# Will this change to a Trainium2 kernel pass its check?

The kernel runs 4 model parts in a row (aimv2, gmlpb, mamba370, rnnt) on the 8 cores of one Trainium2 chip. It is written with Tile and Bass and kept as a source tree under src/, which a build step joins into one file. The check builds it, runs it in the instruction-level simulator with the race detector on, and compares the outputs with a reference. The source before the change passes.

## The change

~~~diff
--- a/src/aimv2/front.py
+++ b/src/aimv2/front.py
@@ -126,5 +126,5 @@
             flips = [lambda sec, n=n, step=step: step(sec, self.s[n][:, 0:FREE], self.cs[n]) for n, step in enumerate(own)]
             self.rounds(SPLIT, ROWS + 2, Filler(flips))
 SPLIT = 8
-LAG = 3
+LAG = 2
 
--- a/src/common/section.py
+++ b/src/common/section.py
@@ -12,7 +12,7 @@
         self.lane = env.sections % LANES
         self.eng, self.sem, self.count = {}, {}, {}
         self.seen = {}
-        self.cells, self.whole = [], {}
+        self.cells, self.whole, self.of_tile = [], {}, {}
         self.done = {}
     def engine(self, e):
         if e not in self.eng:
@@ -38,33 +38,42 @@
             for (_, e), (n, tile) in last.items():
                 self.done.setdefault((self.sem[e], n), []).append(tile)
         return self.guard.__exit__(*error)
+    def _new(self, tile, bank, whole):
+        c = Cell(tile, bank)
+        self.cells.append(c)
+        self.of_tile.setdefault(id(tile), []).append(c)
+        if whole:
+            self.whole[id(tile)] = c
+        return c
     def part(self, tile):
-        self.cells.append(Cell(tile))
-        return self.cells[-1]
+        return self._new(tile, False, False)
     def parts(self, tile, n):
         return [self.part(tile) for _ in range(n)]
+    def bank_part(self, tile):
+        return self._new(tile, True, False)
     def cell(self, tile):
-        return self._one(tile, False)
+        return self.whole.get(id(tile)) or self._new(tile, False, True)
     def bank(self, tile):
-        return self._one(tile, True)
-    def bank_part(self, tile):
-        self.cells.append(Cell(tile, bank=True))
-        return self.cells[-1]
-    def _one(self, tile, bank):
-        if id(tile) not in self.whole:
-            self.cells.append(Cell(tile, bank))
-            self.whole[id(tile)] = self.cells[-1]
-        return self.whole[id(tile)]
+        return self.whole.get(id(tile)) or self._new(tile, True, True)
+    def _kin(self, cells):
+        for c in cells:
+            whole = self.whole.get(id(c.tile))
+            if c is whole:
+                yield from self.of_tile[id(c.tile)]
+            else:
+                yield c
+                if whole:
+                    yield whole
     def _wait(self, e, other, count):
         if self.seen.get((e, other), 0) < count:
             self.eng[e].wait_ge(self.sem[other], count)
             self.seen[e, other] = count
     def _waits(self, e, reads, writes):
         need = {}
-        for c in (*reads, *writes):
+        for c in self._kin((*reads, *writes)):
             if c.wrote and (c.wrote[0] != e or e != "pe"):
                 need[c.wrote[0]] = max(need.get(c.wrote[0], 0), c.wrote[1])
-        for c in (*writes, *(c for c in reads if c.bank)):
+        for c in self._kin((*writes, *(c for c in reads if c.bank))):
             for other, n in c.readers.items():
                 if other != e:
                     need[other] = max(need.get(other, 0), n)
--- a/src/common/stream.py
+++ b/src/common/stream.py
@@ -8,18 +8,39 @@
     def __init__(self, env):
         self.env = env
         self.sems = [env.tc.alloc_semaphore(f"load{n}") for n in range(RING)]
+        self.slots = [[env.tc.alloc_semaphore(f"piece{turn}{n}") for n in range(FLIGHT)] for turn in range(2)]
         self.count, self.gate = 0, None
     def hold(self, gate):
         self.gate = gate
+    def _begin(self, done):
+        section = self.env.tc.tile_critical(name=f"load{self.count}", done=done)
+        gate, self.count, self.gate = self.gate, self.count + 1, None
+        return section, gate
     def load(self, tile, *pairs):
-        env, sync, sem = self.env, self.env.nc.sync, self.sems[self.count % RING]
-        with env.tc.tile_critical(name=f"load{self.count}", done={(sem, 16 * len(pairs)): [tile]}):
-            if self.gate is not None:
-                sync.wait_ge(self.gate.sem, 1)
+        sync, sem = self.env.nc.sync, self.sems[self.count % RING]
+        section, gate = self._begin({(sem, 16 * len(pairs)): [tile]})
+        with section:
+            if gate is not None:
+                sync.wait_ge(gate.sem, 1)
             for out, in_ in pairs:
                 sync.dma_start(out=out, in_=in_).then_inc(sem, 16)
-        self.count, self.gate = self.count + 1, None
-        return tile
+    def load_gently(self, tile, pairs, flight=None):
+        sync, slots = self.env.nc.sync, self.slots[self.count % 2][: flight or FLIGHT]
+        counts = [len(range(n, len(pairs), len(slots))) for n in range(len(slots))]
+        section, gate = self._begin({(sem, 16 * n): [tile] for sem, n in zip(slots, counts) if n})
+        with section:
+            if gate is not None:
+                sync.wait_ge(gate.sem, 1)
+            for n, (out, in_) in enumerate(pairs):
+                sem, before = slots[n % len(slots)], n // len(slots)
+                if before:
+                    sync.wait_ge(sem, 16 * before)
+                sync.dma_start(out=out, in_=in_).then_inc(sem, 16)
+FLIGHT = 3
+def pieces(out, src, n):
+    k = out.shape[1]
+    edges = [k * i // n for i in range(n + 1)]
+    return [(out[:, lo:hi], src[:, lo:hi]) for lo, hi in zip(edges, edges[1:])]
 def tiles(ap, p=128):
     return ap.rearrange("(k p) m -> p k m", p=p)
 
--- a/src/gmlpb/weights.py
+++ b/src/gmlpb/weights.py
@@ -1,7 +1,7 @@
 from src.common import tokens
 from src.common.env import ALU, AXIS_X, BF16, F32
 from src.common.pe import flips, product
-from src.common.stream import tiles
+from src.common.stream import pieces, tiles
 from src.common.vectors import Columns, rows_of
 from src.gmlpb.config import DIM, FT, HALF, K, OWN, TOKENS, U, WIDE
 TILES = TOKENS // 128
@@ -17,7 +17,7 @@
     src = tiles(env.ins["gmlpb_w_in0"][:])
     if name == "out":
         w = env.keep("g.wout", [OWN, U, DIM], BF16)
-        env.stream.load(w, (w[:], tiles(env.ins["gmlpb_w_out0"][:], OWN)))
+        env.stream.load_gently(w, pieces(w[:], tiles(env.ins["gmlpb_w_out0"][:], OWN), 4))
     else:
         lo = {"side": HALF, "main": 0}[name]
         w = env.keep("g.w" + name, [128, K, HALF], BF16)
--- a/src/mamba370/config.py
+++ b/src/mamba370/config.py
@@ -6,7 +6,6 @@
 UT = VT + 2
 INNER = 2048
 KJ = HALF // 128
-KO = INNER // 128
 T = TOKENS // 128
 TAPS = 4
 OWN = 64
--- a/src/mamba370/leave.py
+++ b/src/mamba370/leave.py
@@ -2,21 +2,20 @@
 from src.common.norms import rstd_wide
 from src.common.pe import flips, matmul
 from src.common.section import Section
-from src.mamba370.config import DIM, INNER, KJ, KO, OWN
+from src.mamba370.config import DIM, INNER, KJ, OWN
 NJ = DIM // 128
 def tile(env, sec, j, f):
-    wo, got, ps, n = env["m.wo"], env[f"m.got{f}"], env.banks[1 + j // KJ], KO // 2
+    wo, got, ps = env[f"m.wo{f}"], env[f"m.got{f}"], env.banks[1 + j // KJ]
     out = ps[:, OWN * (j % KJ) : OWN * (j % KJ + 1)]
-    rows = [wo[(2 * r + f) // n][:, (2 * r + f) % n, 128 * j : 128 * (j + 1)] for r in range(8)]
-    calls = [matmul(out, rows[r], got[:, r, :], j % KJ + f + r == 0, f == 1 and r == 7, check=False) for r in range(8)]
-    sec.pe([sec.cell(got), *(sec.cell(w) for w in wo)], [sec.bank(ps)], calls)
+    calls = [matmul(out, wo[:, r, 128 * j : 128 * (j + 1)], got[:, r, :], j % KJ + f + r == 0, f == 1 and r == 7, check=False) for r in range(8)]
+    sec.pe([sec.cell(got), sec.cell(wo)], [sec.bank(ps)], calls)
 def add(env, sec, half):
     rstd, x, y, ps = env["m.rstd"], env["g.yT"], env["m.yT"], env.banks[1 + half]
     t = env.tile("m.t", [128, KJ, OWN], F32)
     cols = ps[:, 0 : KJ * OWN].rearrange("p (j t) -> p j t", j=KJ)
     sec.do("dve", [sec.bank(ps), sec.cell(rstd)], [sec.cell(t)], "tensor_tensor", out=t[:], in0=cols, in1=rstd[:].unsqueeze(1).to_broadcast([128, KJ, OWN]), op=ALU.mult)
     sec.do("dve", [sec.cell(t), sec.cell(x)], [sec.cell(y)], "tensor_tensor", out=y[:, KJ * half : KJ * (half + 1), :], in0=t[:], in1=x[:, :, 0:OWN], op=ALU.add)
-def project(env, gate):
+def project(env, gate, late):
     ones = env["c.ones"]
     env.keep("m.yT", [128, NJ, OWN], BF16)
     rstd = env.keep("m.rstd", [128, OWN], F32)
@@ -25,6 +24,9 @@
         for f in range(2):
             got, sq = env[f"m.got{f}"], env.tile("m.sq", [128, 8, OWN], BF16)
             sec.do("dve", [sec.cell(got)], [sec.cell(sq)], "tensor_tensor", out=sq[:], in0=got[:], in1=got[:], op=ALU.mult)
+            if f == 0:
+                for step in late:
+                    step(sec)
             tile(env, sec, 0, f)
             sec.pe([sec.cell(sq), sec.cell(ones)], [bank], [matmul(ps[:, 0:OWN], ones[:], sq[:, r, :], f + r == 0, f == 1 and r == 7) for r in range(8)])
             if f:
--- a/src/mamba370/plan.py
+++ b/src/mamba370/plan.py
@@ -1,5 +1,5 @@
 from src.common.arena import Buf
-from src.mamba370.config import DIM, KJ, KO, OWN, OWN_HEADS, PACK, T, TAPS, TOKENS, UT, VAL, VT
+from src.mamba370.config import DIM, KJ, OWN, OWN_HEADS, PACK, T, TAPS, TOKENS, UT, VAL, VT
 UCOLS = UT * 128
 BUFS = [
     Buf("m.wz", 2 * KJ * VAL * 2, "a.f2", "g.pos"),
@@ -10,8 +10,8 @@
     Buf("m.wze", KJ * VAL * 2, "a.down", "m.ssm"),
     Buf("m.wue", KJ * UCOLS * 2, "a.down", "m.ssm"),
     Buf("m.wdte", KJ * OWN_HEADS * 2, "a.down", "m.ssm"),
-    Buf("m.wo0", KO // 2 * DIM * 2, "a.down", "r.rec"),
-    Buf("m.wo1", KO // 2 * DIM * 2, "g.out", "r.rec"),
+    Buf("m.wo0", 8 * DIM * 2, "a.down", "r.rec"),
+    Buf("m.wo1", 8 * DIM * 2, "g.out", "r.rec"),
     Buf("m.cols", 64 * 4, "a.f0", "m.out"),
     Buf("m.cols.raw", 256, "a.f0", "a.f3"),
     Buf("m.conv", UT * TAPS * 256, "a.f2", "m.ssm"),
--- a/src/mamba370/weights.py
+++ b/src/mamba370/weights.py
@@ -1,9 +1,9 @@
 from concourse import bass
 from src.common.env import ACT, ALU, BF16, F32
 from src.common.pe import matmul
-from src.common.stream import tiles
+from src.common.stream import pieces, tiles
 from src.common.vectors import Columns, rows_of
-from src.mamba370.config import DIM, KJ, KO, OWN_HEADS, T, TAPS, UT, VAL, VT
+from src.mamba370.config import DIM, KJ, OWN_HEADS, T, TAPS, UT, VAL, VT
 FOLDED = (("m.wu", "m.wue", UT * 128), ("m.wz", "m.wze", VAL), ("m.wdt", "m.wdte", OWN_HEADS))
 def vectors(env):
     nc, ins, pid = env.nc, env.ins, env.pid
@@ -35,11 +35,13 @@
         w = env.keep(key, [128, 2 * KJ, n], BF16)
         env.stream.load(w, (w[:], tiles(ins["mamba370_" + name][:])))
     env.keep("m.conv", [128, UT, TAPS, 128], BF16)
-def load_out(env, half):
-    n = KO // 2
-    w = env.tile(f"m.wo{half}", [128, n, DIM], BF16)
-    env.stream.load(w, (w[:], tiles(env.ins["mamba370_w_o"][128 * n * half : 128 * n * (half + 1)])))
-    env.kept.setdefault("m.wo", []).append(w)
+def load_out(env, f):
+    w = env.keep(f"m.wo{f}", [128, 8, DIM], BF16)
+    src = env.ins["mamba370_w_o"][:].rearrange("(r f p) m -> f p r m", f=VT, p=128)[f]
+    if f:
+        env.stream.load_gently(w, pieces(w[:], src, 8))
+    else:
+        env.stream.load(w, (w[:], src))
 def diagonals(env):
     vec, table, ident = env["m.vec"], env["m.cols"], env["c.ident"]
     half, out = env.keep("m.halfg", [128, 2 * KJ], F32), env["m.conv"]
@@ -71,11 +73,9 @@
         for f in range(VT):
             sec.do("dve", [bank, sec.cell(ident)], [sec.cell(skips)], "tensor_scalar", out=skips[:, f, :], in0=ident[:], scalar1=ps[:, f : f + 1], scalar2=None, op0=ALU.mult)
     return [step]
-def gain(env, half):
-    table, g, n = env["m.cols"], env["m.vec"]["g_o"], KO // 2
-    wo = env["m.wo"][half]
-    def step(sec, k):
-        col = g[:, n * half + k : n * half + k + 1]
-        sec.do("dve", [sec.cell(table)], [sec.part(wo)], "tensor_scalar", out=wo[:, k, :], in0=wo[:, k, :], scalar1=col, scalar2=None, op0=ALU.mult)
-    return [lambda sec, k=k: step(sec, k) for k in range(n)]
+def gain(env, f):
+    table, g, wo = env["m.cols"], env["m.vec"]["g_o"], env[f"m.wo{f}"]
+    def step(sec, r):
+        sec.do("dve", [sec.cell(table)], [sec.part(wo)], "tensor_scalar", out=wo[:, r, :], in0=wo[:, r, :], scalar1=g[:, VT * r + f : VT * r + f + 1], scalar2=None, op0=ALU.mult)
+    return [lambda sec, r=r: step(sec, r) for r in range(8)]
 
--- a/src/rnnt/weights.py
+++ b/src/rnnt/weights.py
@@ -1,6 +1,6 @@
 from src.common.env import BF16
 from src.common.pe import flips
-from src.common.stream import tiles
+from src.common.stream import pieces, tiles
 from src.common.vectors import Columns, rows_of
 from src.rnnt.config import DIM, GATES, K, SEQS, U, UP
 BIAS = {"b_in": (0, GATES), "b_mup": (GATES, UP), "b_mdown": (GATES + UP, DIM), "b_o": (GATES + UP + DIM, DIM)}
@@ -23,5 +23,5 @@
     shapes = {"w_in": ("r.win", K, GATES), "w_back": ("r.wback", K, GATES), "w_o": ("r.wo", K, DIM), "w_mup": ("r.wup", K, UP), "w_mdown": ("r.wdown", U, DIM)}
     key, k, m = shapes[name]
     t = env.keep(key, [128, k, m], BF16)
-    env.stream.load(t, (t[:], tiles(env.ins["rnnt_" + name][:])))
+    env.stream.load_gently(t, pieces(t[:], tiles(env.ins["rnnt_" + name][:]), 8 if k > K else 4), 2 if name in ("w_mup", "w_mdown") else None)
 
--- a/src/schedule.py
+++ b/src/schedule.py
@@ -34,9 +34,9 @@
     norms.constants(env)
     consts.upper(env, 512)
     embed.columns(env)
-    loads.rows(env, 0, 4)
+    loads.rows(env, 0, 3)
     loads.qkv(env)
-    loads.rows(env, 4, 10)
+    loads.rows(env, 3, 10)
     loads.wo(env)
     loads.gate_up(env, 0, 0)
     loads.gate_up(env, 0, 1)
@@ -120,9 +120,9 @@
     for name in ("w_back", "w_in", "w_o"):
         rnnt_weights.load(env, name)
     gated.send(env["m.prod1"][:])
-    run_steps(env, "states", states + recur.opening(env) + mamba_weights.gain(env, 1), 3)
+    run_steps(env, "states", states + recur.opening(env), 3)
     arrived = Gate(env, "gated")
-    leave.project(env, arrived)
+    leave.project(env, arrived, mamba_weights.gain(env, 1))
     env.stream.hold(arrived)
     for name in ("w_mup", "w_mdown"):
         rnnt_weights.load(env, name)
~~~

## Review

The diff rewrites Stream.load, adds load_gently with two sets of three semaphores named piece, and selects the set by self.count % 2. What do RING, the allocation of the load semaphores and the rest of src/common/stream.py say about how a semaphore is reused by later loads?

~~~text
$ cat -n src/common/stream.py | sed -n '1,40p'
1	RING = 12
2	class Gate:
3	    def __init__(self, env, name):
4	        self.sem = env.tc.alloc_semaphore(f"gate_{name}")
5	    def open(self, sec, engine):
6	        sec.engine(engine).nop().then_inc(self.sem, 1)
7	class Stream:
8	    def __init__(self, env):
9	        self.env = env
10	        self.sems = [env.tc.alloc_semaphore(f"load{n}") for n in range(RING)]
11	        self.count, self.gate = 0, None
12	    def hold(self, gate):
13	        self.gate = gate
14	    def load(self, tile, *pairs):
15	        env, sync, sem = self.env, self.env.nc.sync, self.sems[self.count % RING]
16	        with env.tc.tile_critical(name=f"load{self.count}", done={(sem, 16 * len(pairs)): [tile]}):
17	            if self.gate is not None:
18	                sync.wait_ge(self.gate.sem, 1)
19	            for out, in_ in pairs:
20	                sync.dma_start(out=out, in_=in_).then_inc(sem, 16)
21	        self.count, self.gate = self.count + 1, None
22	        return tile
23	def tiles(ap, p=128):
24	    return ap.rearrange("(k p) m -> p k m", p=p)
~~~

The lines show RING = 12 and a done threshold that starts again at 16 times the pairs for each load, without a clear in this file. The diff's load_gently likewise waits on 16 * before from zero. Where does the library define tile_critical and its done argument?

~~~text
$ grep -rnE 'tile_critical|sem_clear|clear_sem|\bdone\b' lib/concourse
(library or docs, not printed)
~~~

The grep pointed to lib/concourse/tile_rust.pyi line 849 for the definition, a stub without the body. Which docs lines state how a semaphore named in done= is reused by another section?

~~~text
$ grep -rnE 'tile_critical|done=' docs
(library or docs, not printed)
~~~

The grep pointed to docs/trainium-docs/programming-models/02-tile.md line 147: a value in done= is relative to the count at which its section is entered, which lets sections share a semaphore. What do lines 118 to 175 say about waits inside a body, several done keys for one tile, and two sections on one semaphore that are in flight together?

~~~text
$ cat -n docs/trainium-docs/programming-models/02-tile.md | sed -n '118,180p'
(library or docs, not printed)
~~~

The lines say that, for a semaphore listed in done=, counts continue across the sections of one context, the count at entry is added to the body's own waits, and a core's own next increment waits for the earlier section's count, so piece reuse stays ordered. The diff moves gain(env, 1), keeps m.wo0 and m.wo1 under keys of their own, and shifts rows. What phases and load order does src/schedule.py give these?

~~~text
$ cat -n src/schedule.py | sed -n '28,107p'
28	        env.stream = Stream(env)
29	        layers(env)
30	def layers(env):
31	    env.nc.scalar.preload_act_table_set("natural_log_exp_and_others")
32	    consts.identity(env)
33	    consts.ones(env)
34	    norms.constants(env)
35	    consts.upper(env, 512)
36	    embed.columns(env)
37	    loads.rows(env, 0, 4)
38	    loads.qkv(env)
39	    loads.rows(env, 4, 10)
40	    loads.wo(env)
41	    loads.gate_up(env, 0, 0)
42	    loads.gate_up(env, 0, 1)
43	    embed.own_rows(env)
44	    permute = gmlpb_weights.load_positions(env)
45	    loads.gate_up(env, 1, 0)
46	    own = embed.own_steps(env)
47	    loads.gate_up(env, 1, 1)
48	    vectors = gmlpb_weights.vectors(env)
49	    loads.gate_up(env, 2, 0)
50	    loads.gate_up(env, 2, 1)
51	    attention = front.Front(env)
52	    attention.emit_embed()
53	    heads = embed.exchange(env, 0)
54	    attention.emit(Filler(permute))
55	    heads.send(env["a.mix0"][:])
56	    heads = embed.exchange(env, 1)
57	    attention.emit_rest(own)
58	    loads.gate_up(env, 3, 0)
59	    loads.gate_up(env, 3, 1)
60	    heads.send(env["a.mix1"][:])
61	    env.whole_banks()
62	    arrived = Gate(env, "heads")
63	    back.project(env, arrived, [env["a.vec"].step])
64	    env.stream.hold(arrived)
65	    for c in (4, 5):
66	        loads.gate_up(env, c, 0)
67	        loads.gate_up(env, c, 1)
68	    mamba_weights.vectors(env)
69	    for n in range(4):
70	        loads.down(env, n)
71	    side = inner.exchange(env)
72	    sums = gmlpb_weights.sums(env)
73	    first = Filler(vectors, gmlpb_weights.positions(env), sums[:2])
74	    back.hidden(env, env["a.chunks"], 0, 12, first)
75	    mamba_weights.load(env)
76	    taps, shift = mamba_weights.diagonals(env), gmlpb_weights.shift(env)
77	    second = Filler(sums[2:], [env["m.vec"].step], taps[:6], shift[:1], taps[6:10], shift[1:2], taps[10:14], shift[2:], taps[14:])
78	    back.hidden(env, env["a.chunks"], 12, 22, second)
79	    folds = Filler(mamba_weights.fold(env))
80	    for name in ("side", "main"):
81	        gmlpb_weights.load(env, name)
82	    mamba_weights.load_out(env, 0)
83	    back.down(env, 0, 2, folds)
84	    back.down(env, 2, 4, Filler())
85	    back.rows(env, 0, 0, 4, 0)
86	    inner.norm(env)
87	    back.down(env, 4, 6, Filler())
88	    inner.flip(env)
89	    back.down(env, 6, 8, Filler())
90	    inner.side(env)
91	    side.send(env["g.sent"][:].rearrange("p (s f) -> p s f", s=8))
92	    mixed = outer.exchange(env, 0)
93	    inner.main_half(env)
94	    run_steps(env, "small", folds.rest() + mamba_weights.small(env), 18)
95	    arrived = Gate(env, "side")
96	    outer.mix(env, 0, arrived)
97	    env.stream.hold(arrived)
98	    gmlpb_weights.load(env, "out")
99	    mixed.send(env["g.mixed0"][:])
100	    mixed = outer.exchange(env, 1)
101	    outer.mix(env, 1)
102	    mixed.send(env["g.mixed1"][:])
103	    rows = enter.exchange(env)
104	    run_steps(env, "gain", mamba_weights.gain(env, 0), 9)
105	    back.rows(env, 0, 4, 8, 0)
106	    back.rows(env, 1, 0, 8, 1)
107	    outer.project(env)
~~~

The lines show load_out(env, 0) at line 82, gain(env, 0) at line 104 and load of "out" behind a hold at lines 97 to 98, but end before the moved gain. Following the diff's last hunk, what loads, gates and phases surround load_out(env, 1), leave.project and the rnnt loads?

~~~text
$ cat -n src/schedule.py | sed -n '105,175p'
105	    back.rows(env, 0, 4, 8, 0)
106	    back.rows(env, 1, 0, 8, 1)
107	    outer.project(env)
108	    states = rnnt_weights.vectors(env)
109	    enter.norm(env)
110	    rows.send(env["m.own"][:].rearrange("p k t -> p (k t)"))
111	    gated = mixer.exchange(env, 0)
112	    outer.rows(env)
113	    arrived = Gate(env, "rows")
114	    heads = core.first(env, arrived, 12)
115	    gated.send(env["m.prod0"][:])
116	    gated = mixer.exchange(env, 1)
117	    core.last(env, *heads)
118	    env.stream.hold(arrived)
119	    mamba_weights.load_out(env, 1)
120	    for name in ("w_back", "w_in", "w_o"):
121	        rnnt_weights.load(env, name)
122	    gated.send(env["m.prod1"][:])
123	    run_steps(env, "states", states + recur.opening(env) + mamba_weights.gain(env, 1), 3)
124	    arrived = Gate(env, "gated")
125	    leave.project(env, arrived)
126	    env.stream.hold(arrived)
127	    for name in ("w_mup", "w_mdown"):
128	        rnnt_weights.load(env, name)
129	    emit.store(env)
130	    Store(env, 1).send([(env["g.y"][:], 0, ("grid", "tail", "b"))])
131	    recur.run(env, Filler(leave.rest(env)))
132	    Store(env, 2).send([(env["m.y"][:], 0, ("grid", "tail"))])
133	    y3 = Store(env, 3)
134	    rnnt_head.head(env)
135	    y3.send([(env["r.y"][:], 0, ("grid",))])
136	def run_steps(env, name, steps, warming):
137	    with Section(env, name) as sec:
138	        for step in steps:
139	            step(sec)
140	        warm(env, sec, warming)
~~~

The lines show load_out(env, 1) held on gate rows, then w_back, w_in, w_o, states, and leave.project, which is given gate gated, on which the w_mup load is held. Hazards now: the dropped return value of load, the split wo key, phase ends of m.cols and r.* buffers, cell waits in Section, LAG 2. Who uses load's result, KO, m.wo, m.cols, LAG or _one, and where do phases and buffers lie?

~~~text
$ grep -rnE 'stream\.load\(|\bKO\b|m\.wo|LAG|_one\(|Buf\("(r\.(w|s|g)[a-z]*|g\.wout|m\.(cols|wo.|sq|t|rstd|yT|got.))"|phase' src
src/aimv2/front.py:86:                if i == LAG - 1:
src/aimv2/front.py:88:                if i >= LAG:
src/aimv2/front.py:89:                    self.embed(i - LAG, keys, queries, values)
src/aimv2/front.py:90:            for i in range(ROWS - LAG, ROWS - 2):
src/aimv2/front.py:129:LAG = 3
src/aimv2/weights.py:12:        env.stream.load(xs[i], (xs[i][:], env.ins["aimv2_x"][128 * i : 128 * (i + 1), :]))
src/aimv2/weights.py:15:    env.stream.load(w, *((w[:, n], env.ins["aimv2_w_" + name][:].rearrange("(p k) m -> p k m", k=K)) for n, name in ((1, "k"), (0, "q"), (2, "v"))))
src/aimv2/weights.py:18:    env.stream.load(w, (w[:], tiles(env.ins["aimv2_w_o"][:])))
src/aimv2/weights.py:22:    env.stream.load(t, (t[:], tiles(env.ins["aimv2_w_" + name][:, lo:hi])))
src/aimv2/weights.py:27:    env.stream.load(w, (w[:], tiles(env.ins["aimv2_w_down"][:])[:, lo:hi]))
src/common/section.py:47:        return self._one(tile, False)
src/common/section.py:49:        return self._one(tile, True)
src/common/section.py:53:    def _one(self, tile, bank):
src/gmlpb/plan.py:6:    Buf("g.wout", U * DIM * 2, "g.in", "g.out"),
src/gmlpb/weights.py:20:        env.stream.load(w, (w[:], tiles(env.ins["gmlpb_w_out0"][:], OWN)))
src/gmlpb/weights.py:24:        env.stream.load(w, (w[:], src[:, :, lo : lo + HALF]))
src/gmlpb/weights.py:28:    env.stream.load(raw, (raw[:], tiles(w[:])))
src/mamba370/config.py:9:KO = INNER // 128
src/mamba370/plan.py:2:from src.mamba370.config import DIM, KJ, KO, OWN, OWN_HEADS, PACK, T, TAPS, TOKENS, UT, VAL, VT
src/mamba370/plan.py:13:    Buf("m.wo0", KO // 2 * DIM * 2, "a.down", "r.rec"),
src/mamba370/plan.py:14:    Buf("m.wo1", KO // 2 * DIM * 2, "g.out", "r.rec"),
src/mamba370/plan.py:15:    Buf("m.cols", 64 * 4, "a.f0", "m.out"),
src/mamba370/plan.py:42:    Buf("m.got0", 8 * OWN * 2, "m.proj", "r.rec"),
src/mamba370/plan.py:43:    Buf("m.got1", 8 * OWN * 2, "m.proj", "r.rec"),
src/mamba370/plan.py:44:    Buf("m.sq", 8 * OWN * 2, "m.out", "m.out", bufs=2),
src/mamba370/plan.py:45:    Buf("m.rstd", OWN * 4, "m.out", "r.rec"),
src/mamba370/plan.py:46:    Buf("m.t", KJ * OWN * 4, "m.out", "r.rec", bufs=2),
src/mamba370/plan.py:47:    Buf("m.yT", DIM // 128 * OWN * 2, "m.out", "r.head"),
src/mamba370/leave.py:5:from src.mamba370.config import DIM, INNER, KJ, KO, OWN
src/mamba370/leave.py:8:    wo, got, ps, n = env["m.wo"], env[f"m.got{f}"], env.banks[1 + j // KJ], KO // 2
src/mamba370/weights.py:6:from src.mamba370.config import DIM, KJ, KO, OWN_HEADS, T, TAPS, UT, VAL, VT
src/mamba370/weights.py:33:    env.stream.load(wu, (wu[:, :, 0:VAL], own), (wu[:, :, VAL:], tiles(ins["mamba370_w_u"][:, 2048:2304])))
src/mamba370/weights.py:36:        env.stream.load(w, (w[:], tiles(ins["mamba370_" + name][:])))
src/mamba370/weights.py:39:    n = KO // 2
src/mamba370/weights.py:40:    w = env.tile(f"m.wo{half}", [128, n, DIM], BF16)
src/mamba370/weights.py:41:    env.stream.load(w, (w[:], tiles(env.ins["mamba370_w_o"][128 * n * half : 128 * n * (half + 1)])))
src/mamba370/weights.py:42:    env.kept.setdefault("m.wo", []).append(w)
src/mamba370/weights.py:75:    table, g, n = env["m.cols"], env["m.vec"]["g_o"], KO // 2
src/mamba370/weights.py:76:    wo = env["m.wo"][half]
src/rnnt/plan.py:4:    Buf("r.win", K * GATES * 2, "g.out", "r.rec"),
(48 lines in all)
~~~

No listed stream.load line uses a returned value; every listed line with KO, m.wo or _one is one that the diff removes or replaces; m.sq runs from m.out to m.out, so m.cols, ending at m.out, likely includes it. The grep found LAG in front.py lines 86 to 90. In what order do producer and consumer stand there?

~~~text
$ cat -n src/aimv2/front.py | sed -n '26,105p'
26	        self.cws = sec.parts(self.w, K)
27	    def warm(self):
28	        ones, ps = self.env["c.ones"], self.t[1][:, 0:128]
29	        self.sec.pe([self.sec.cell(ones)], [self.ct[1]], [matmul(ps, ones[:], ones[:], True, True) for _ in range(WARM)])
30	    def square(self, i):
31	        ss, rstd = self.ss[:, i : i + 1], self.rstd[:, i : i + 1]
32	        self.sec.do("act", [self.cx[i]], [self.cjunk, self.css[i]], "activation", out=self.junk[:], in_=self.x[i][:], func=ACT.Square, scale=1.0 / 32, accum_out=ss)
33	        rstd_column(self.env, self.sec, rstd, ss, self.css[i], self.crstd[i])
34	    def scale(self, i):
35	        self.sec.do("dve", [self.cx[i], self.crstd[i]], [self.cxn[i % 3]], "tensor_scalar",
36	                    out=self.xn[i % 3][:], in0=self.x[i][:], scalar1=self.rstd[:, i : i + 1], scalar2=None, op0=ALU.mult)
37	    def flip(self, i):
38	        xn, tr = self.xn[i % 3], self.t[i % 2][:].bitcast(BF16).rearrange("p (k t) -> p k t", k=K)
39	        self.sec.pe([self.cxn[i % 3], self.cid], [self.ct[i % 2]], flips([tr[:, k, :] for k in range(K)], [xn[:, k::K] for k in range(K)], self.env["c.ident"][:]))
40	    def keep(self, i):
41	        tr = self.t[i % 2][:].bitcast(BF16).rearrange("p (k t) -> p k t", k=K)
42	        self.sec.do("dve", [self.ct[i % 2]], [self.ch[i]], "tensor_copy", out=self.h[:, :, 128 * i : 128 * (i + 1)], in_=tr)
43	    def fold(self):
44	        g = self.env["a.ga"]
45	        for k in range(K):
46	            self.sec.do("dve", [self.sec.cell(g)], [self.cws[k]], "tensor_scalar", out=self.w[:, :, k, :], in0=self.w[:, :, k, :], scalar1=g[:, k : k + 1], scalar2=None, op0=ALU.mult)
47	    def project(self, which, i, ps, cps):
48	        b = i % 4
49	        out, h, w = ps[:, 128 * b : 128 * (b + 1)], self.h[:, :, 128 * i : 128 * (i + 1)], self.w[:, which]
50	        pairs = [(h[:, k, :], w[:, k, :]) if which == 2 else (w[:, k, :], h[:, k, :]) for k in range(K)]
51	        self.sec.pe([*self.cws, self.ch[i]], [cps], product(out, pairs))
52	    def evacuate(self, which, g, ps, cps, e):
53	        at, n = FREE * g, WIDTHS[g]
54	        ps = ps[:, 0:n]
55	        if which == 2:
56	            self.copy(e, [cps], [self.cv[g]], self.v[:, 4 * g : 4 * g + n // 128, :], ps.rearrange("p (b e) -> p b e", e=128))
57	        elif which == 1:
58	            self.copy(e, [cps], [self.ck[g]], self.k[:, at : at + n], ps)
59	        elif e == "act":
60	            self.sec.do(e, [cps], [self.cq[g]], "mul", out=self.q[:, at : at + n], in_=ps, mul=SCALE)
61	        else:
62	            self.sec.do(e, [cps], [self.cq[g]], "tensor_scalar", out=self.q[:, at : at + n], in0=ps, scalar1=SCALE, scalar2=None, op0=ALU.mult)
63	    def group(self, which, g, ps, cps, e):
64	        for i in range(4 * g, 4 * g + WIDTHS[g] // 128):
65	            self.project(which, i, ps, cps)
66	        self.evacuate(which, g, ps, cps, e)
67	    def thirds(self):
68	        third = lambda n, g: self.s[n][:, FREE * g : FREE * (g + 1)]
69	        keys = [(third(0, 0), self.cs[0]), (third(0, 1), self.cs[0]), (third(0, 2), self.cs2[0])]
70	        return keys, (third(1, 0), self.cs[1]), [(third(1, 1), self.cs[1]), (third(1, 2), self.cs2[1]), (third(1, 0), self.cs[1])]
71	    def emit_embed(self):
72	        with Section(self.env, "embed") as self.sec:
73	            self.cells(self.sec)
74	            keys, queries, values = self.thirds()
75	            self.warm()
76	            for i in range(3):
77	                self.square(i)
78	            self.scale(0)
79	            for i in range(ROWS):
80	                if i + 1 < ROWS:
81	                    self.scale(i + 1)
82	                self.flip(i)
83	                if i + 3 < ROWS:
84	                    self.square(i + 3)
85	                self.keep(i)
86	                if i == LAG - 1:
87	                    self.fold()
88	                if i >= LAG:
89	                    self.embed(i - LAG, keys, queries, values)
90	            for i in range(ROWS - LAG, ROWS - 2):
91	                self.embed(i, keys, queries, values)
92	            for i in (ROWS - 2, ROWS - 1):
93	                self.project(1, i, *keys[2])
94	            for g, e in enumerate(("act", "dve", "act")):
95	                self.evacuate(1, g, *keys[g], e)
96	    def embed(self, i, keys, queries, values):
97	        self.project(1, i, *keys[i // 4])
98	        if i < 4:
99	            self.project(0, i, *queries)
100	        self.project(2, i, *values[i // 4])
101	        if i == 3:
102	            self.evacuate(0, 0, *queries, "act")
103	            self.evacuate(2, 0, *values[0], "dve")
104	    def emit(self, filler):
105	        with Section(self.env, "front") as self.sec:
~~~

With LAG = 2, lines 79 to 93 still embed rows in order 0 to ROWS - 3 once each: keep(i) and fold() precede embed(i - 2), and the second range is empty. Open: whether widened waits in Section can target a later count and whether done covers new parts. How does src/common/section.py record counts and leave the section?

~~~text
$ cat -n src/common/section.py | sed -n '1,80p'
1	LANES = 2
2	ENGINES = {"pe": "tensor", "act": "scalar", "dve": "vector", "pool": "gpsimd", "sp": "sync"}
3	class Cell:
4	    def __init__(self, tile, bank=False):
5	        self.tile, self.bank = tile, bank
6	        self.wrote = None
7	        self.readers = {}
8	class Section:
9	    def __init__(self, env, name):
10	        self.env, self.name = env, name
11	        env.sections += 1
12	        self.lane = env.sections % LANES
13	        self.eng, self.sem, self.count = {}, {}, {}
14	        self.seen = {}
15	        self.cells, self.whole = [], {}
16	        self.done = {}
17	    def engine(self, e):
18	        if e not in self.eng:
19	            self.eng[e] = getattr(self.env.nc, ENGINES[e])
20	            key = (e, self.lane)
21	            if key not in self.env.lanes:
22	                self.env.lanes[key] = self.env.tc.alloc_semaphore(f"steps_{e}{self.lane}")
23	            self.sem[e], self.count[e] = self.env.lanes[key], 0
24	        return self.eng[e]
25	    def __enter__(self):
26	        self.guard = self.env.tc.tile_critical(name=self.name, done=self.done)
27	        self.guard.__enter__()
28	        return self
29	    def __exit__(self, *error):
30	        if error[0] is None:
31	            last = {}
32	            for c in self.cells:
33	                for e, n in (*c.readers.items(), *([c.wrote] if c.wrote else [])):
34	                    key = (id(c.tile), e)
35	                    last[key] = (max(n, last.get(key, (0, None))[0]), c.tile)
36	            for e in self.eng:
37	                self.done.setdefault((self.sem[e], self.count[e]), [])
38	            for (_, e), (n, tile) in last.items():
39	                self.done.setdefault((self.sem[e], n), []).append(tile)
40	        return self.guard.__exit__(*error)
41	    def part(self, tile):
42	        self.cells.append(Cell(tile))
43	        return self.cells[-1]
44	    def parts(self, tile, n):
45	        return [self.part(tile) for _ in range(n)]
46	    def cell(self, tile):
47	        return self._one(tile, False)
48	    def bank(self, tile):
49	        return self._one(tile, True)
50	    def bank_part(self, tile):
51	        self.cells.append(Cell(tile, bank=True))
52	        return self.cells[-1]
53	    def _one(self, tile, bank):
54	        if id(tile) not in self.whole:
55	            self.cells.append(Cell(tile, bank))
56	            self.whole[id(tile)] = self.cells[-1]
57	        return self.whole[id(tile)]
58	    def _wait(self, e, other, count):
59	        if self.seen.get((e, other), 0) < count:
60	            self.eng[e].wait_ge(self.sem[other], count)
61	            self.seen[e, other] = count
62	    def _waits(self, e, reads, writes):
63	        need = {}
64	        for c in (*reads, *writes):
65	            if c.wrote and (c.wrote[0] != e or e != "pe"):
66	                need[c.wrote[0]] = max(need.get(c.wrote[0], 0), c.wrote[1])
67	        for c in (*writes, *(c for c in reads if c.bank)):
68	            for other, n in c.readers.items():
69	                if other != e:
70	                    need[other] = max(need.get(other, 0), n)
71	        for other, n in need.items():
72	            self._wait(e, other, n)
73	    def _note(self, e, reads, writes):
74	        self.count[e] += 1
75	        for c in reads:
76	            c.readers[e] = self.count[e]
77	        for c in writes:
78	            c.wrote, c.readers = (e, self.count[e]), {}
79	    def do(self, e, reads, writes, call, *more, **args):
80	        engine = self.engine(e)
~~~

Lines 73 to 78 count upward in traced order, so every wait that _kin adds names an earlier instruction, and lines 31 to 39 take the parts of a tile into done. Open: the row split at 3, keys in env.kept, piece counts against U and K, and what shares SP. What do definitions of these show across src?

~~~text
$ grep -rnE 'nc\.sync\b|"sp"|\bxs\b|def (keep|tile|__getitem__|enter)\b|self\.kept|(gate|arrived)\.open|^(K|U|OWN|HALF|ROWS|VT|VAL|KJ|DIM|UP|WIDE)\b.* = |^(K|U|ROWS)\b|alloc_semaphore' src
src/aimv2/config.py:2:K = DIM // 128
src/aimv2/config.py:3:ROWS = TOKENS // 128
src/aimv2/front.py:40:    def keep(self, i):
src/aimv2/weights.py:4:WIDE = 512
src/aimv2/weights.py:9:    xs = env.kept.setdefault("a.x", [])
src/aimv2/weights.py:11:        xs.append(env.tile("a.x", [128, DIM], BF16))
src/aimv2/weights.py:12:        env.stream.load(xs[i], (xs[i][:], env.ins["aimv2_x"][128 * i : 128 * (i + 1), :]))
src/aimv2/embed.py:9:    env.nc.sync.dma_start(out=g[:], in_=env.ins["aimv2_g_a"][:].rearrange("(p k) -> p k", k=K))
src/aimv2/embed.py:20:        nc.sync.dma_start(out=xo[:], in_=mine[lo:hi, :])
src/aimv2/attend.py:91:                self.kept(i - 2)
src/aimv2/back.py:31:                gate.open(sec, "pe")
src/common/tokens.py:6:OWN = A + B + C
src/common/tokens.py:28:    nc.sync.dma_start(out=mine[0:GRID, :].rearrange("(o i j) d -> o i j d", o=1, i=STEPS), in_=grid(ap)[bass.ds(pid, 1)])
src/common/tokens.py:31:            nc.sync.dma_start(out=mine[at : at + n, :].unsqueeze(0), in_=run(ap, run_name)[bass.ds(pid, 1)])
src/common/section.py:2:ENGINES = {"pe": "tensor", "act": "scalar", "dve": "vector", "pool": "gpsimd", "sp": "sync"}
src/common/section.py:22:                self.env.lanes[key] = self.env.tc.alloc_semaphore(f"steps_{e}{self.lane}")
src/common/arena.py:51:    def tile(self, name, shape, dtype):
src/common/stream.py:4:        self.sem = env.tc.alloc_semaphore(f"gate_{name}")
src/common/stream.py:10:        self.sems = [env.tc.alloc_semaphore(f"load{n}") for n in range(RING)]
src/common/stream.py:15:        env, sync, sem = self.env, self.env.nc.sync, self.sems[self.count % RING]
src/common/vectors.py:14:            env.nc.sync.dma_start(out=self.raw[at : at + n, :], in_=ap)
src/common/vectors.py:26:    def __getitem__(self, key):
src/common/env.py:15:        self.pid = self.nc.sync.partition_id()
src/common/env.py:16:        self.kept = {}
src/common/env.py:17:    def tile(self, name, shape, dtype):
src/common/env.py:35:    def keep(self, name, shape, dtype):
src/common/env.py:36:        self.kept[name] = self.arena.tile(name, shape, dtype)
src/common/env.py:37:        return self.kept[name]
src/common/env.py:38:    def __getitem__(self, name):
src/common/env.py:39:        return self.kept[name]
src/common/store.py:18:                self.env.nc.sync.dma_start(out=dest, in_=src)
src/common/store.py:19:        self.way.send(pieces, mine, lambda: self.env.nc.sync.dma_start(out=self.out[:, :], in_=self.land[:, :], max_dma_last_dim=self.out.shape[1]))
src/gmlpb/config.py:2:K = DIM // 128
src/gmlpb/config.py:3:OWN = 96
src/gmlpb/config.py:6:U = HALF // OWN
src/gmlpb/weights.py:13:    env.nc.sync.dma_start(out=bias[:, 0:WIDE], in_=ins["gmlpb_b_in0"][:].unsqueeze(0))
src/gmlpb/weights.py:14:    env.nc.sync.dma_start(out=bias[:, WIDE:], in_=ins["gmlpb_b_out0"][:].unsqueeze(0))
src/gmlpb/weights.py:30:    nc.sync.dma_start(out=plain[:], in_=b[:].rearrange("t d -> (t d)").partition_broadcast(OWN))
src/gmlpb/outer.py:19:                gate.open(sec, "pe")
src/mamba370/config.py:4:VAL = OWN_HEADS * HEAD
(56 lines in all)
~~~

env.keep at lines 35 to 37 stores one tile per name, row tiles at weights.py lines 9 to 12 append in index order, gates open on pe in back.py and outer.py, and SP also carries stores. Open: m.cols, now read in leave.project, ends at m.out. How does arena.tile at line 51 treat a phase end and place bytes?

~~~text
$ cat -n src/common/arena.py | sed -n '1,75p'
1	from dataclasses import dataclass
2	SBUF_BYTES = 207 * 1024
3	BANK_BYTES = 2048
4	@dataclass(frozen=True)
5	class Buf:
6	    name: str
7	    bytes: int
8	    first: str
9	    last: str
10	    bufs: int = 1
11	    @property
12	    def size(self):
13	        return -(-self.bytes // 32) * 32 * self.bufs
14	@dataclass(frozen=True)
15	class Bank:
16	    name: str
17	    bank: int
18	    banks: int = 1
19	    bufs: int = 1
20	def fit(bufs, order):
21	    done = []
22	    for b in bufs:
23	        span = (order[b.first], order[b.last])
24	        assert span[0] <= span[1], b
25	        taken = sorted((o, o + d.size) for d, s, o in done if s[0] <= span[1] and span[0] <= s[1])
26	        at = 0
27	        for lo, hi in taken:
28	            if at + b.size <= lo:
29	                break
30	            at = max(at, hi)
31	        if at + b.size > SBUF_BYTES:
32	            return None, b
33	        done.append((b, span, at))
34	    return {b.name: (at, b) for b, _, at in done}, None
35	def place(bufs, order, tries=400):
36	    bufs = sorted(bufs, key=lambda b: (-b.size * (1 + order[b.last] - order[b.first]), b.name))
37	    for _ in range(tries):
38	        found, stuck = fit(bufs, order)
39	        if found:
40	            return found
41	        at = bufs.index(stuck)
42	        bufs.insert(at // 2, bufs.pop(at))
43	    raise AssertionError(f"no room for {stuck}")
44	class Arena:
45	    def __init__(self, tc, stack, stages, bufs, banks):
46	        order = {s: i for i, s in enumerate(stages)}
47	        self.at = place(bufs, order)
48	        self.banks = {b.name: b for b in banks}
49	        self.sb = stack.enter_context(tc.sbuf_pool(name="arena", bufs=1))
50	        self.ps = stack.enter_context(tc.psum_pool(name="banks", bufs=1))
51	    def tile(self, name, shape, dtype):
52	        at, b = self.at[name]
53	        size = dtype.size(dtype) if hasattr(dtype, "size") else 4
54	        for n in shape[1:]:
55	            size *= n
56	        assert size <= b.bytes, f"{name}: {size} > {b.bytes}"
57	        return self.sb.tile(list(shape), dtype, offset=at, bufs=b.bufs, tag=name, name=name.replace(".", "_"))
58	    def bank(self, name, shape, dtype):
59	        b = self.banks[name]
60	        return self.ps.tile(list(shape), dtype, offset=b.bank * BANK_BYTES, bufs=b.bufs, tag=name, name=name.replace(".", "_"),
61	                            padded_shape=None)
~~~

Line 25 treats spans that share a stage as overlapping, both ends included, so m.cols and m.wo1 keep bytes apart from m.sq, m.rstd, m.t and m.yT of stage m.out. Open: the moved gain against the gate and PE order in leave.project. Where does src/mamba370/leave.py open the gate, and who else reads wo or got?

~~~text
$ cat -n src/mamba370/leave.py | sed -n '1,65p'
1	from src.common.env import ALU, BF16, F32
2	from src.common.norms import rstd_wide
3	from src.common.pe import flips, matmul
4	from src.common.section import Section
5	from src.mamba370.config import DIM, INNER, KJ, KO, OWN
6	NJ = DIM // 128
7	def tile(env, sec, j, f):
8	    wo, got, ps, n = env["m.wo"], env[f"m.got{f}"], env.banks[1 + j // KJ], KO // 2
9	    out = ps[:, OWN * (j % KJ) : OWN * (j % KJ + 1)]
10	    rows = [wo[(2 * r + f) // n][:, (2 * r + f) % n, 128 * j : 128 * (j + 1)] for r in range(8)]
11	    calls = [matmul(out, rows[r], got[:, r, :], j % KJ + f + r == 0, f == 1 and r == 7, check=False) for r in range(8)]
12	    sec.pe([sec.cell(got), *(sec.cell(w) for w in wo)], [sec.bank(ps)], calls)
13	def add(env, sec, half):
14	    rstd, x, y, ps = env["m.rstd"], env["g.yT"], env["m.yT"], env.banks[1 + half]
15	    t = env.tile("m.t", [128, KJ, OWN], F32)
16	    cols = ps[:, 0 : KJ * OWN].rearrange("p (j t) -> p j t", j=KJ)
17	    sec.do("dve", [sec.bank(ps), sec.cell(rstd)], [sec.cell(t)], "tensor_tensor", out=t[:], in0=cols, in1=rstd[:].unsqueeze(1).to_broadcast([128, KJ, OWN]), op=ALU.mult)
18	    sec.do("dve", [sec.cell(t), sec.cell(x)], [sec.cell(y)], "tensor_tensor", out=y[:, KJ * half : KJ * (half + 1), :], in0=t[:], in1=x[:, :, 0:OWN], op=ALU.add)
19	def project(env, gate):
20	    ones = env["c.ones"]
21	    env.keep("m.yT", [128, NJ, OWN], BF16)
22	    rstd = env.keep("m.rstd", [128, OWN], F32)
23	    with Section(env, "mleave") as sec:
24	        ps, bank = env.banks[0], sec.bank(env.banks[0])
25	        for f in range(2):
26	            got, sq = env[f"m.got{f}"], env.tile("m.sq", [128, 8, OWN], BF16)
27	            sec.do("dve", [sec.cell(got)], [sec.cell(sq)], "tensor_tensor", out=sq[:], in0=got[:], in1=got[:], op=ALU.mult)
28	            tile(env, sec, 0, f)
29	            sec.pe([sec.cell(sq), sec.cell(ones)], [bank], [matmul(ps[:, 0:OWN], ones[:], sq[:, r, :], f + r == 0, f == 1 and r == 7) for r in range(8)])
30	            if f:
31	                gate.open(sec, "pe")
32	                rstd_wide(env, sec, rstd[:], ps[:, 0:OWN], INNER, bank, sec.cell(rstd))
33	            for j in range(1, KJ):
34	                tile(env, sec, j, f)
35	        add(env, sec, 0)
36	def rest(env):
37	    y, ident, out = env["m.yT"], env["c.ident"], env.keep("m.y", [OWN, DIM], BF16)
38	    def rows(sec, half):
39	        ps, js = env.banks[1 + half], range(KJ * half, KJ * (half + 1))
40	        tr = ps[0:OWN].bitcast(BF16)[:, 0 : 128 * KJ].rearrange("p (j d) -> p j d", j=KJ)
41	        sec.pe([sec.cell(y), sec.cell(ident)], [sec.bank(ps)], flips([tr[:, j - js[0], :] for j in js], [y[:, j, :] for j in js], ident[:]))
42	        sec.do("act", [sec.bank(ps)], [sec.part(out)], "copy", out=out[:, 128 * js[0] : 128 * (js[0] + KJ)].rearrange("p (j d) -> p j d", j=KJ), in_=tr)
43	    halves = [lambda sec, j=j, f=f: tile(env, sec, j, f) for f in range(2) for j in range(KJ, NJ)]
44	    return [lambda sec: rows(sec, 0)] + halves + [lambda sec: add(env, sec, 1), lambda sec: rows(sec, 1)]
~~~

leave.py line 31 opens the gate on pe behind tile(env, sec, 0, 1), and lines 28, 34 and 43 read m.wo and got through tile(). The moved gain precedes those m.wo1 reads in the new section. Still open: the semaphore budget, the rearranged DRAM index, and the rnnt K and U values. Does the changed kernel pass the check?

## Verdict

1. The change issues some loads in pieces, regroups w_o by f, moves gain(env, 1) into leave.project, widens Section waits and lowers LAG.
2. Piece counts: each slot's next DMA waits for 16 * before, so one DMA per slot is in flight. For a semaphore listed in done=, 02-tile.md lines 147 to 157 add the entry count to body waits and hold the next section's increments until the old count is complete; increments from other cores are not held (line 174). The tile is finished when all its keys are reached.
3. SP order: the new waits concern DMAs already issued on SP. load_out(env, 1), schedule.py line 119, precedes the held w_mup load, so gate gated needs nothing behind it in traced order.
4. m.wo1: Tile orders the load before the DVE gain. In the section, cell(wo) yields all gain parts, so PE waits before tile(env, sec, 0, 1) and the gate at leave.py line 31. done (section.py lines 31 to 39) covers later readers.
5. Values: row block 2r + f meets got f, block r, and gain column VT * r + f, as before if VT is 2, which is likely.
6. Memory: sizes are likely unchanged; arena.py line 25 includes both stage ends, so m.cols outlives the moved gain.
7. LAG 2: front.py lines 79 to 93 call embed for rows 0 to ROWS - 3 once each, in order, after keep and fold; the last two rows get only the key projection there (lines 92 to 93).
8. Widened waits name earlier counts (section.py lines 73 to 78).
9. The heaviest risk, a blocked SP queue, closes by step 3. Semaphore budget, DRAM indexing and rnnt shapes stay open, with refusal unlikely.

Forecast: passes.

## The check

~~~text
tile_stack_aimv2_gmlpb_mamba370_rnnt.py: 41 modules, 1929 lines
Relative error of output 0 in the simulator: 3.250e-03
Relative error of output 1 in the simulator: 5.164e-03
Relative error of output 2 in the simulator: 6.909e-03
Relative error of output 3 in the simulator: 8.131e-03
1 passed
~~~

## What the pass rests on

The check passed. The moved gain writes m.wo1 through parts in the section whose PE reads use cell(wo), which makes _kin the leading candidate for the guard. What exact lines of src/common/section.py now connect whole cells to parts and turn that into waits?

~~~text
$ cat -n src/common/section.py | sed -n '41,100p'
41	    def _new(self, tile, bank, whole):
42	        c = Cell(tile, bank)
43	        self.cells.append(c)
44	        self.of_tile.setdefault(id(tile), []).append(c)
45	        if whole:
46	            self.whole[id(tile)] = c
47	        return c
48	    def part(self, tile):
49	        return self._new(tile, False, False)
50	    def parts(self, tile, n):
51	        return [self.part(tile) for _ in range(n)]
52	    def bank_part(self, tile):
53	        return self._new(tile, True, False)
54	    def cell(self, tile):
55	        return self.whole.get(id(tile)) or self._new(tile, False, True)
56	    def bank(self, tile):
57	        return self.whole.get(id(tile)) or self._new(tile, True, True)
58	    def _kin(self, cells):
59	        for c in cells:
60	            whole = self.whole.get(id(c.tile))
61	            if c is whole:
62	                yield from self.of_tile[id(c.tile)]
63	            else:
64	                yield c
65	                if whole:
66	                    yield whole
67	    def _wait(self, e, other, count):
68	        if self.seen.get((e, other), 0) < count:
69	            self.eng[e].wait_ge(self.sem[other], count)
70	            self.seen[e, other] = count
71	    def _waits(self, e, reads, writes):
72	        need = {}
73	        for c in self._kin((*reads, *writes)):
74	            if c.wrote and (c.wrote[0] != e or e != "pe"):
75	                need[c.wrote[0]] = max(need.get(c.wrote[0], 0), c.wrote[1])
76	        for c in self._kin((*writes, *(c for c in reads if c.bank))):
77	            for other, n in c.readers.items():
78	                if other != e:
79	                    need[other] = max(need.get(other, 0), n)
80	        for other, n in need.items():
81	            self._wait(e, other, n)
82	    def _note(self, e, reads, writes):
83	        self.count[e] += 1
84	        for c in reads:
85	            c.readers[e] = self.count[e]
86	        for c in writes:
87	            c.wrote, c.readers = (e, self.count[e]), {}
88	    def do(self, e, reads, writes, call, *more, **args):
89	        engine = self.engine(e)
90	        self._waits(e, reads, writes)
91	        ins = getattr(engine, call)(*more, **args)
92	        ins.then_inc(self.sem[e], 1)
93	        self._note(e, reads, writes)
94	        return ins
95	    def pe(self, reads, writes, calls):
96	        engine = self.engine("pe")
97	        self._waits("pe", reads, writes)
98	        for call, more, args in calls:
99	            ins = getattr(engine, call)(*more, **args)
100	        ins.then_inc(self.sem["pe"], 1)
~~~

The earlier reading of leave.py showed PE reading m.wo in each tile step and the sq matmuls behind tile(env, sec, 0, f). The diff puts the late steps between the first square and that tile. In what order do the DVE and PE steps of leave.project now stand, and which other wait could cover m.wo1?

~~~text
$ cat -n src/mamba370/leave.py | sed -n '1,40p'
1	from src.common.env import ALU, BF16, F32
2	from src.common.norms import rstd_wide
3	from src.common.pe import flips, matmul
4	from src.common.section import Section
5	from src.mamba370.config import DIM, INNER, KJ, OWN
6	NJ = DIM // 128
7	def tile(env, sec, j, f):
8	    wo, got, ps = env[f"m.wo{f}"], env[f"m.got{f}"], env.banks[1 + j // KJ]
9	    out = ps[:, OWN * (j % KJ) : OWN * (j % KJ + 1)]
10	    calls = [matmul(out, wo[:, r, 128 * j : 128 * (j + 1)], got[:, r, :], j % KJ + f + r == 0, f == 1 and r == 7, check=False) for r in range(8)]
11	    sec.pe([sec.cell(got), sec.cell(wo)], [sec.bank(ps)], calls)
12	def add(env, sec, half):
13	    rstd, x, y, ps = env["m.rstd"], env["g.yT"], env["m.yT"], env.banks[1 + half]
14	    t = env.tile("m.t", [128, KJ, OWN], F32)
15	    cols = ps[:, 0 : KJ * OWN].rearrange("p (j t) -> p j t", j=KJ)
16	    sec.do("dve", [sec.bank(ps), sec.cell(rstd)], [sec.cell(t)], "tensor_tensor", out=t[:], in0=cols, in1=rstd[:].unsqueeze(1).to_broadcast([128, KJ, OWN]), op=ALU.mult)
17	    sec.do("dve", [sec.cell(t), sec.cell(x)], [sec.cell(y)], "tensor_tensor", out=y[:, KJ * half : KJ * (half + 1), :], in0=t[:], in1=x[:, :, 0:OWN], op=ALU.add)
18	def project(env, gate, late):
19	    ones = env["c.ones"]
20	    env.keep("m.yT", [128, NJ, OWN], BF16)
21	    rstd = env.keep("m.rstd", [128, OWN], F32)
22	    with Section(env, "mleave") as sec:
23	        ps, bank = env.banks[0], sec.bank(env.banks[0])
24	        for f in range(2):
25	            got, sq = env[f"m.got{f}"], env.tile("m.sq", [128, 8, OWN], BF16)
26	            sec.do("dve", [sec.cell(got)], [sec.cell(sq)], "tensor_tensor", out=sq[:], in0=got[:], in1=got[:], op=ALU.mult)
27	            if f == 0:
28	                for step in late:
29	                    step(sec)
30	            tile(env, sec, 0, f)
31	            sec.pe([sec.cell(sq), sec.cell(ones)], [bank], [matmul(ps[:, 0:OWN], ones[:], sq[:, r, :], f + r == 0, f == 1 and r == 7) for r in range(8)])
32	            if f:
33	                gate.open(sec, "pe")
34	                rstd_wide(env, sec, rstd[:], ps[:, 0:OWN], INNER, bank, sec.cell(rstd))
35	            for j in range(1, KJ):
36	                tile(env, sec, j, f)
37	        add(env, sec, 0)
38	def rest(env):
39	    y, ident, out = env["m.yT"], env["c.ident"], env.keep("m.y", [OWN, DIM], BF16)
40	    def rows(sec, half):
~~~

The lines show leave.project lines 26 to 31: square 0, the late gains, tile(0, 0), square sums, then square 1 and tile(0, 1), with PE waiting for square 1 at line 31 behind tile(0, 1). Section lines 58 to 75 connect cell(wo) with the gain parts. Does the run fail once line 62 yields the whole cell alone?

Line 62 of src/common/section.py makes a read of a whole cell wait for writes recorded on the parts of that tile. The moved gain scales m.wo1 on DVE through sec.part(wo), and tile(env, sec, 0, 1) reads it on PE through sec.cell(wo), in one section where Tile adds no waits between instructions. Without the line that PE step waits for DVE at the first square at most, because the wait for the second square comes after it at leave.py line 31. The gain writes and the matmul reads of m.wo1 are then unordered, so the kernel should fail with a data race.

~~~diff
--- a/src/common/section.py
+++ b/src/common/section.py
@@ -59,7 +59,7 @@
         for c in cells:
             whole = self.whole.get(id(c.tile))
             if c is whole:
-                yield from self.of_tile[id(c.tile)]
+                yield c
             else:
                 yield c
                 if whole:
~~~

The build should succeed, and the simulator's race detector should stop the run with RaceCondition on m_wo1, between a DVE tensor_scalar write of gain and a PE matmul read of tile(env, sec, 0, 1) in section mleave.

~~~text
tile_stack_aimv2_gmlpb_mamba370_rnnt.py: 41 modules, 1929 lines
E   concourse.bass_interp.WorkerRaceCondition: Worker process crashed during simulation: 2 (exit code 1), 3 (exit code 1), 4 (exit code 1), 5 (exit code 1), 6 (exit code 1), 7 (exit code 1), 8 (exit code 1)
E   Worker 2 raised bass_rust.RaceCondition: Single-core race (core 1)
E   READ(m_wo1_3754) without proper synchronization with prior op WRITE(m_wo1_3754) which is DVE instruction #304, but this READ is only synchronized with DVE instructions through #303.
E   Prior Instruction I-3850 : DVE TensorScalarPtr wait:S[piece00]>=48 out=[dt.bfloat16@m_wo1_3754_set:[[8192, 128], [1, 1024]]] in=[dt.bfloat16@m_wo1_3754_set:[[8192, 128], [1, 1024]], dt.float32@m_cols_1730_set+9:[[40, 128], [1, 1]]] op0=AluOpType.mult reverse0=False op1=AluOpType.bypass reverse1=False apply_transpose=False is_tensor_scalar_addr=False is_scalar_tensor_tensor=False is_tensor_tensor_scan=False negate_second_output=False  update:S[steps_dve0]++1 layer=timed_kernel
E   Current Instruction I-3901 :  PE Matmult wait:S[DMAHOSTGEN3_88]>=64 out=[dt.float32@b1_1353_set:[[512, 128], [1, 64]]] in=[dt.bfloat16@m_got1_3713_set:[[512, 128], [1, 64]], dt.bfloat16@m_wo1_3754_set:[[8192, 128], [1, 128]]] start_tensor_calc=False stop_tensor_calc=False tile_size=(128, 128) tile_position=(0, 0)  layer=timed_kernel
E   Prior WRITE AP: PhysicalAccessPattern(ap=[[8192, 128], [1, 1024]], offset=0, dtype=dt.bfloat16, dynamic_ap_info=None, memref='m_wo1_3754', memsetref='m_wo1_3754_set', shape_register=None, bass_ap=None)
E   Current READ AP: PhysicalAccessPattern(ap=[[8192, 128], [1, 128]], offset=0, dtype=dt.bfloat16, dynamic_ap_info=None, memref='m_wo1_3754', memsetref='m_wo1_3754_set', shape_register=None, bass_ap=None)
E   Shadow view of prior WRITE:1821
E   Shadow view of current READ:326
E   Prior Instruction Traceback:
E     File "test_sim_stack_aimv2_gmlpb_mamba370_rnnt.py", line 1161, in test_tile_stack_aimv2_gmlpb_mamba370_rnnt
E       _rtest()
E     File "test_sim_stack_aimv2_gmlpb_mamba370_rnnt.py", line 867, in test_tile_stack_aimv2_gmlpb_mamba370_rnnt
E       _ret = tile_stack_aimv2_gmlpb_mamba370_rnnt_kernel(tc, ins, outs)
E     File "src/main.py:19, in tile_stack_aimv2_gmlpb_mamba370_rnnt_kernel
E       schedule__run(tc, ins, outs)
E     File "src/schedule.py:29, in schedule__run
E       schedule__layers(env)
E     File "src/schedule.py:125, in schedule__layers
E       mamba370_leave__project(env, arrived, mamba370_weights__gain(env, 1))
E     File "src/mamba370/leave.py:29, in mamba370_leave__project
E       step(sec)
E     File "src/mamba370/weights.py:80, in <lambda>
E       return [lambda sec, r=r: step(sec, r) for r in range(8)]
E     File "src/mamba370/weights.py:79, in step
E       sec.do("dve", [sec.cell(table)], [sec.part(wo)], "tensor_scalar", out=wo[:, r, :], in0=wo[:, r, :], scalar1=g[:, mamba370_config__VT * r + f : mamba370_config__VT * r + f + 1], scalar2=None, op0=common_env__ALU.mult)
E     File "src/common/section.py:91, in do
E       ins = getattr(engine, call)(*more, **args)
E   Current Instruction Traceback:
E     File "test_sim_stack_aimv2_gmlpb_mamba370_rnnt.py", line 1161, in test_tile_stack_aimv2_gmlpb_mamba370_rnnt
E       _rtest()
E     File "test_sim_stack_aimv2_gmlpb_mamba370_rnnt.py", line 867, in test_tile_stack_aimv2_gmlpb_mamba370_rnnt
E       _ret = tile_stack_aimv2_gmlpb_mamba370_rnnt_kernel(tc, ins, outs)
E     File "src/main.py:19, in tile_stack_aimv2_gmlpb_mamba370_rnnt_kernel
E       schedule__run(tc, ins, outs)
E     File "src/schedule.py:29, in schedule__run
E       schedule__layers(env)
E     File "src/schedule.py:125, in schedule__layers
E       mamba370_leave__project(env, arrived, mamba370_weights__gain(env, 1))
E     File "src/mamba370/leave.py:30, in mamba370_leave__project
...
E     File "src/common/section.py:99, in pe
E       ins = getattr(engine, call)(*more, **args)
E   caused by RuntimeError: in instruction I-3901: OpDebugInfo(OpDebugInfoData { op_name: None, tensorizer_id: None, filename: Some("tile_stack_aimv2_gmlpb_mamba370_rnnt.py"), lineno: Some(215), bass_funcname: Some("common_section__Section.pe"), kernel_name: Some("test_tile_stack_aimv2_gmlpb_mamba370_rnnt:timed_kernel"), 
E   (The other workers' errors are in this exception's `raised`, and on stderr.)
1 failed
~~~

## Why

The moved gain scales `m.wo1` on DVE through `sec.part(wo)`, and `tile(env, sec, 0, 1)` in `src/mamba370/leave.py` reads it on PE through `sec.cell(wo)`, both in section `mleave`. `_kin` in `src/common/section.py` makes that whole-cell read consider the writes noted on the parts. With line 62 reduced to `yield c`, worker 2 raised RaceCondition: the PE read of `m_wo1` was synchronized with DVE only through #303, while the gain's write was #304. The runs do not isolate the piece semaphores, the row split or `LAG = 2`.

Where DVE part writes and a PE whole-cell read of `m.wo1` shared a section, the run with `_kin` reaching the parts passed and the run without it raced; the source before the change passed with that gain in the separate section `states`.

Read before the verdict: src/common/stream.py:1-40, docs/trainium-docs/programming-models/02-tile.md:118-180, src/schedule.py:28-107, src/schedule.py:105-175, src/aimv2/front.py:26-105, src/common/section.py:1-80, src/common/arena.py:1-75, src/mamba370/leave.py:1-65.
